# Will this change to a Trainium2 kernel pass its check?

The kernel runs 3 model parts in a row (gemma1b, dsv2, olmo1) on the 8 cores of one Trainium2 chip. It is written with Tile and Bass and kept as a source tree under src/, which a build step joins into one file. The check builds it, runs it in the instruction-level simulator with the race detector on, and compares the outputs with a reference. The source before the change passes.

## The change

~~~diff
--- a/src/common/leave.py
+++ b/src/common/leave.py
@@ -1,10 +1,10 @@
 from src.common.arena import half
-def rows(nc, s, banks, ident, src, tokens, tiles, out, first=()):
+def rows(nc, s, banks, ident, src, tokens, tiles, out, first=(), each=8):
     pe, act, dve = s.pe, s.act, s.dve
     for line, count in first:
         nc.tensor.wait_ge(line.sem, count)
-    for g, at in enumerate(range(0, tiles, 8)):
-        n = min(8, tiles - at)
+    for g, at in enumerate(range(0, tiles, each)):
+        n = min(each, tiles - at)
         for k in range(n):
             last = nc.tensor.transpose(half(banks[g])[:tokens, 128 * k : 128 * k + 128], src(at + k), ident[:, :])
         full = pe.up(last)
--- a/src/dsv2/output.py
+++ b/src/dsv2/output.py
@@ -3,9 +3,9 @@
 from src.dsv2.config import OWN, SPLIT
 HALF = 128 * SPLIT
 def rows(env, m, half, every, place):
-    c, bank, nat = env.c, env.banks[2 + half], (m.nat0, m.nat1)[half]
-    with env.lanes.section("dsv2.rows", [m.y1t, c.ident, nat, bank]) as s:
-        leave.rows(env.nc, s, [bank], c.ident, lambda k: m.y1t[:, SPLIT * half + k, :], OWN, SPLIT, nat)
+    c, banks, nat = env.c, env.banks[2:4], (m.nat0, m.nat1)[half]
+    with env.lanes.section("dsv2.rows", [m.y1t, c.ident, nat, *banks]) as s:
+        leave.rows(env.nc, s, banks, c.ident, lambda k: m.y1t[:, SPLIT * half + k, :], OWN, SPLIT, nat, each=SPLIT // 2)
     env.nc.scalar.dma_start(place(every[half])(0), nat[:OWN, :])
 def buffers(env):
     return [env.nc.dram_tensor(f"y1_all{half}", [8 * OWN, HALF], BF16) for half in range(2)]
--- a/src/olmo1/plan.py
+++ b/src/olmo1/plan.py
@@ -7,6 +7,7 @@
     "wv": (W + 138752, [128, 16, 256], BF16),
     "wo0": (W + 112384, [128, 8, 256], BF16),
     "wo1": (W + 146944, [128, 8, 256], BF16),
+    "pause": (W + 112384, [128, 1024], BF16),
     "mean": (A + 3264, [128, 6], F32),
     "cen": (A + 2496, [128, 16, 6], F32),
     "cg": (A + 2880, [128, 16, 6], F32),
@@ -14,6 +15,7 @@
     "rs": (A + 20704, [128, 8], F32),
     "h": (A + 20512, [128, 16, 6], BF16),
     "hall": (A + 13280, [128, 8, 16, 6], BF16),
+    "hp": (A + 17504, [128, 16, 48], BF16),
     "qk": (A + 14816, [128, 192], BF16),
     "turned": (A + 15200, [128, 192], F32),
     "qr": (A + 15968, [128, 192], BF16),
--- a/src/olmo1/token.py
+++ b/src/olmo1/token.py
@@ -2,15 +2,16 @@
 from src.olmo1.config import HEADS, PAIRS, SEQS, TILES
 def run(env, m):
     nc, lanes, c, b = env.nc, env.lanes, env.c, env.banks
-    uses = [m.hall, m.wq, m.wk, m.wv, m.qk, m.turned, m.qr, m.vt, m.prod, c.turn64, c.gain, *b[:3]]
+    uses = [m.hall, m.hp, m.wq, m.wk, m.wv, m.qk, m.turned, m.qr, m.vt, m.prod, c.turn64, c.gain, *b[:3]]
     with lanes.section("olmo.token", uses) as s:
         pe, act, dve = s.pe, s.act, s.dve
+        nc.tensor.wait_ge(dve.sem, dve.up(nc.vector.tensor_copy(m.hp[:].rearrange("p n (c t) -> p c n t", c=8), m.hall[:])))
         for i, w in enumerate((m.wq, m.wk, m.wv)):
             bank = b[0] if i < 2 else b[1]
             for h in range(HEADS):
                 at = PAIRS * (i % 2) + SEQS * h
                 for k in range(TILES):
-                    last = nc.tensor.matmul(bank[:, at : at + SEQS], w[:, k, 128 * h : 128 * h + 128], m.hall[:, :, k, :], start=k == 0, stop=k == TILES - 1)
+                    last = nc.tensor.matmul(bank[:, at : at + SEQS], w[:, k, 128 * h : 128 * h + 128], m.hp[:, k, :], start=k == 0, stop=k == TILES - 1)
             if i:
                 full = pe.up(last)
             if i == 1:
--- a/src/schedule.py
+++ b/src/schedule.py
@@ -113,7 +113,7 @@
         r.gather(3, d.y0a[:, FOLDED:, :])
         d_latent.run(env, d)
         r.gather(4, d.lat[:])
-        stream.sent(env.lanes, [g.pause])
+        stream.sent(env.lanes)
         stream.gate()
         stream.run([load] for load in lifts[1:3])
         nc.scalar.preload_act_table_set(GELU)
@@ -147,7 +147,7 @@
         d_attn_out.run(env, d, True)
         r.gather(4, d.h2b0[:])
         r.gather(5, d.h2b1[:])
-        stream.sent(env.lanes, [g.pause, g.pause, g.pause])
+        stream.sent(env.lanes, [g.pause, g.pause])
         env.nc.scalar.preload_act_table_set(SILU)
         d_ffn.lift(env, d)
 def dsv2_ffn(env, d, g, o):
@@ -155,7 +155,7 @@
     stream.gate()
     stream.run(d_layer.lower_loads(env, d))
     more = o_layer.loads(env, o)
-    stream.run((more["k"][:2], more["k"][2:]))
+    stream.run((more["k"][:1], more["k"][1:2]))
     env.nc.scalar.preload_act_table_set(LOG_EXP)
     g_fold.start(env, g, True)
     d_ffn.pack_more(env, d)
@@ -176,7 +176,7 @@
         env.stream.run((more["qkv"][:1], more["qkv"][1:]))
         g_output.own(env, g, y0)
         r.to_rank0(6, g.nat[:48, :], g_output.place(y0))
-        d_ffn.lift_piece(env, d, 3, 6)
+        d_ffn.lift_piece(env, d, 3, 5)
         nc.scalar.preload_act_table_set(LOG_EXP)
         d_fold.first(env, d)
         o_cache.run(env, o, 0)
@@ -185,15 +185,19 @@
         o_entry.finish(env, o)
         r.gather(1, o.h[:])
         r.scatter(5, d.y1t[:, :, 0:6].rearrange("p (s n) t -> p s n t", s=8))
-        env.stream.sent(env.lanes)
+        env.stream.sent(env.lanes, [o.pause, o.pause])
         env.stream.gate()
-        env.stream.run((more["v"], more["wo"]))
+        env.stream.run((more["k"][2:], more["v"], more["wo"]))
         o_scores.prepare(env, o)
+        nc.scalar.preload_act_table_set(SILU)
+        d_ffn.lift_piece(env, d, 5, 6)
+        nc.scalar.preload_act_table_set(LOG_EXP)
+        d_ffn.lower_piece(env, d, 0, 4)
+        o_token.run(env, o)
+        d_ffn.lower_piece(env, d, 4, 9)
+        r.scatter(3, d.partb0[:])
         o_cache.run(env, o, 2)
         o_cache.run(env, o, 3)
-        d_ffn.lower_piece(env, d, 0, 9)
-        o_token.run(env, o)
-        r.scatter(3, d.partb0[:])
         d_ffn.lower_piece(env, d, 9, 14, o_scores.products(env, o, each=4))
         o_scores.weights(env, o)
         d_ffn.lower_piece(env, d, 14, 16)
~~~

## Review

The change moves olmo loads, adds tiles pause and hp, splits the dsv2 output rows over two banks, and reorders the token pass. How does src/schedule.py order the stream, the sections and the DMA calls around these edits?

~~~text
$ cat -n src/schedule.py | sed -n '90,169p'
90	    stream = env.stream
91	    stream.gate()
92	    down0, down1 = g_layer.lower_loads(env, g)
93	    more = d_layer.attention_loads(env, d)
94	    stream.run(([more["w_kv"]], down0, down1, [more["w_q"]], [more["w_lift"]], more["w_o"]))
95	    d_ffn.prepare(env, d.gate0, d.gate1, d.up0)
96	    d_keys.prepare(env, d)
97	    keys = d_layer.fold_kv(env, d, lambda i: range(3 * i - 12, 3 * i - 9) if i >= 4 else ())
98	    queries = d_layer.fold_q(env, d, lambda i: (i - 2,) if 2 <= i < 8 else range(6, 9) if i == 8 else ())
99	    g_ffn.first(env, g, keys, queries)
100	def dsv2_attention(env, d, g, o):
101	    nc, tc, stream = env.nc, env.tc, env.stream
102	    lifts = d_layer.lift_loads(env, d)
103	    with Round(tc, [g.sumsa0[:], g.sumsa1[:], d.yall0[:], d.yall1[:], d.latall[:]]) as r:
104	        r.scatter(0, g.parta0[:])
105	        r.scatter(1, g.parta1[:])
106	        stream.sent(env.lanes)
107	        stream.gate()
108	        stream.batch(lifts[0])
109	        g_ffn.lift_piece(env, g, 0, 4)
110	        nc.scalar.preload_act_table_set(LOG_EXP)
111	        g_fold.run(env, g, False, d.y0a)
112	        r.gather(2, d.y0a[:, :FOLDED, :])
113	        r.gather(3, d.y0a[:, FOLDED:, :])
114	        d_latent.run(env, d)
115	        r.gather(4, d.lat[:])
116	        stream.sent(env.lanes, [g.pause])
117	        stream.gate()
118	        stream.run([load] for load in lifts[1:3])
119	        nc.scalar.preload_act_table_set(GELU)
120	        g_ffn.lift_piece(env, g, 4, 7, banks=(3, 4, 6))
121	        d_ffn.prepare(env, d.up1)
122	        d_ffn.prepare_lower(env, d)
123	        stream.batch(lifts[3])
124	        nc.scalar.preload_act_table_set(LOG_EXP)
125	        d_queries.squares(env, d)
126	        d_queries.products(env, d, 0)
127	        d_queries.products(env, d, 1)
128	        d_queries.turn(env, d)
129	        d_keys.rotary(env, d)
130	        d_keys.run(env, d)
131	    env.nc.gpsimd.tensor_copy(env.c.y0t[:, :, :OWN], d.y0a[:])
132	    d_scores.run(env, d)
133	def dsv2_out(env, d, g, o):
134	    stream = env.stream
135	    with Round(env.tc, [d.sumsx[:], d.sums0[:], d.sums1[:], d.hall2a[:], d.hall2b0[:], d.hall2b1[:], g.sumsb[:]]) as r:
136	        d_mix.start(env, d)
137	        r.scatter(0, d.partx[:])
138	        d_mix.products(env, d, 0)
139	        r.scatter(1, d.part0[:])
140	        d_mix.products(env, d, 1)
141	        r.scatter(2, d.part1[:])
142	        g_ffn.lower_piece(env, g, 0, 4)
143	        d_attn_out.run(env, d, False)
144	        r.gather(3, d.h2a[:])
145	        g_ffn.lower_piece(env, g, 4, 9)
146	        r.scatter(6, g.partb[:])
147	        d_attn_out.run(env, d, True)
148	        r.gather(4, d.h2b0[:])
149	        r.gather(5, d.h2b1[:])
150	        stream.sent(env.lanes, [g.pause, g.pause, g.pause])
151	        env.nc.scalar.preload_act_table_set(SILU)
152	        d_ffn.lift(env, d)
153	def dsv2_ffn(env, d, g, o):
154	    stream = env.stream
155	    stream.gate()
156	    stream.run(d_layer.lower_loads(env, d))
157	    more = o_layer.loads(env, o)
158	    stream.run((more["k"][:2], more["k"][2:]))
159	    env.nc.scalar.preload_act_table_set(LOG_EXP)
160	    g_fold.start(env, g, True)
161	    d_ffn.pack_more(env, d)
162	    g_fold.finish(env, g, True, env.c.y0t)
163	    env.nc.scalar.preload_act_table_set(SILU)
164	    d_ffn.lift_piece(env, d, 0, 3, split=SPLIT)
165	    d_ffn.lower(env, d)
166	    g_output.rows(env, g)
167	def tail(env, g, d, o, outs):
168	    nc, tc = env.nc, env.tc
169	    y0, y1 = g_output.buffer(env), d_output.buffers(env)
~~~

What follows the reordered block in src/schedule.py, and in which order do the sections run after it?

~~~text
$ cat -n src/schedule.py | sed -n '170,245p'
170	    into = [d.sumsa[:], o.hall[:], o.mixall[:], d.sumsb0[:], d.sumsb1[:], o.res[:], y0[:], y1[0][:], y1[1][:], o.rows[:]]
171	    with Round(tc, into) as r:
172	        r.scatter(0, d.parta[:])
173	        env.stream.sent(env.lanes)
174	        env.stream.gate()
175	        more = o_layer.loads(env, o)
176	        env.stream.run((more["qkv"][:1], more["qkv"][1:]))
177	        g_output.own(env, g, y0)
178	        r.to_rank0(6, g.nat[:48, :], g_output.place(y0))
179	        d_ffn.lift_piece(env, d, 3, 6)
180	        nc.scalar.preload_act_table_set(LOG_EXP)
181	        d_fold.first(env, d)
182	        o_cache.run(env, o, 0)
183	        o_entry.start(env, o, d.y1t)
184	        o_cache.run(env, o, 1)
185	        o_entry.finish(env, o)
186	        r.gather(1, o.h[:])
187	        r.scatter(5, d.y1t[:, :, 0:6].rearrange("p (s n) t -> p s n t", s=8))
188	        env.stream.sent(env.lanes)
189	        env.stream.gate()
190	        env.stream.run((more["v"], more["wo"]))
191	        o_scores.prepare(env, o)
192	        o_cache.run(env, o, 2)
193	        o_cache.run(env, o, 3)
194	        d_ffn.lower_piece(env, d, 0, 9)
195	        o_token.run(env, o)
196	        r.scatter(3, d.partb0[:])
197	        d_ffn.lower_piece(env, d, 9, 14, o_scores.products(env, o, each=4))
198	        o_scores.weights(env, o)
199	        d_ffn.lower_piece(env, d, 14, 16)
200	        r.scatter(4, d.partb1[:])
201	        o_scores.flip(env, o)
202	        o_mix.run(env, o)
203	        r.gather(2, o.mix[:])
204	        on_rank0(tc, lambda: g_output.store(env, y0, outs[0], after=r.last_send()))
205	        d_fold.second(env, d, 0)
206	        d_output.rows(env, d, 0, y1, g_output.place)
207	        r.to_rank0(7, d.nat0[:32, :], g_output.place(y1[0]))
208	        on_rank0(tc, lambda: d_output.store(env, y1, 0, outs[1]))
209	        d_fold.second(env, d, 1)
210	        d_output.rows(env, d, 1, y1, g_output.place)
211	        r.to_rank0(8, d.nat1[:32, :], g_output.place(y1[1]))
212	        o_output.project(env, o)
213	        r.to_rank0(9, o.y[:48, :], o_output.place(o.rows))
214	        on_rank0(tc, lambda: (o_output.store_own(env, o, outs[2]), d_output.store(env, y1, 1, outs[1]), o_output.store(env, o, outs[2])))
~~~

Where are sent, gate, run and the pause tiles defined, and where are sent and the pause tiles used, over the whole of src/?

~~~text
$ grep -rnE 'pause|def (sent|gate|run|section|gather|scatter|up)\b|\.sent\(' src
src/olmo1/mix.py:4:def run(env, m):
src/olmo1/cache.py:4:def run(env, m, chunk):
src/olmo1/token.py:3:def run(env, m):
src/gemma1b/mix.py:3:def run(env, m):
src/gemma1b/queries.py:4:def run(env, m):
src/gemma1b/plan.py:33:    "pause": (W + 79744, [128, 1024], BF16),
src/gemma1b/fold.py:4:def run(env, m, second, out):
src/gemma1b/scores.py:4:def run(env, m):
src/gemma1b/attn_out.py:4:def run(env, m):
src/gemma1b/keys.py:5:def run(env, m, t):
src/schedule.py:36:def run(tc, ins, outs, stack):
src/schedule.py:67:        stream.sent(env.lanes)
src/schedule.py:80:        stream.sent(env.lanes)
src/schedule.py:86:        stream.sent(env.lanes, [g.pause])
src/schedule.py:106:        stream.sent(env.lanes)
src/schedule.py:116:        stream.sent(env.lanes, [g.pause])
src/schedule.py:150:        stream.sent(env.lanes, [g.pause, g.pause, g.pause])
src/schedule.py:173:        env.stream.sent(env.lanes)
src/schedule.py:188:        env.stream.sent(env.lanes)
src/common/stream.py:7:    def sent(self, lanes, pause=()):
src/common/stream.py:8:        with lanes.section("sent", list(pause[:1])) as s:
src/common/stream.py:10:            for t in pause:
src/common/stream.py:15:    def gate(self):
src/common/stream.py:29:    def run(self, batches):
src/common/order.py:49:    def up(self, ins):
src/common/order.py:109:    def section(self, name, uses):
src/common/exchange.py:16:    def gather(self, i, mine, pattern="R p n t -> S p R n t"):
src/common/exchange.py:18:    def scatter(self, i, mine, pattern="R p S n t -> S p R n t"):
src/dsv2/latent.py:5:def run(env, m):
src/dsv2/scores.py:3:def run(env, m):
src/dsv2/attn_out.py:5:def run(env, m, second):
src/dsv2/keys.py:21:def run(env, m):
~~~

Line 188 of src/schedule.py is followed by gate and run, and grep placed all three methods in src/common/stream.py; only g.pause existed so far. What does sent wait for, write into the pause tile and signal, and what does gate hold?

~~~text
$ cat -n src/common/stream.py | sed -n '1,60p'
1	class Stream:
2	    DEPTH = 8
3	    def __init__(self, tc):
4	        self.tc, self.turn = tc, 0
5	        self.sems = [tc.alloc_semaphore(f"stream{i}") for i in range(self.DEPTH)]
6	        self.left, self.ticks, self.need = tc.alloc_semaphore("left"), 0, 0
7	    def sent(self, lanes, pause=()):
8	        with lanes.section("sent", list(pause[:1])) as s:
9	            s.pool.up(self.tc.nc.gpsimd.nop())
10	            for t in pause:
11	                self.tc.nc.gpsimd.wait_ge(s.pool.sem, s.pool.n)
12	                s.pool.up(self.tc.nc.gpsimd.memset(t[:], 0.0))
13	            self.tc.nc.gpsimd.nop().then_inc(self.left, 1)
14	        self.ticks += 1
15	    def gate(self):
16	        self.need = self.ticks
17	    def batch(self, *loads, queue=None):
18	        queue = queue or self.tc.nc.sync
19	        sem = self.sems[self.turn % self.DEPTH]
20	        loads = list(loads)
21	        tensors = list({id(load[0]): load[0] for load in loads}.values())
22	        with self.tc.tile_critical(name=f"load{self.turn}", done={(sem, 16 * len(loads)): [t[:] for t in tensors]}):
23	            if self.need:
24	                queue.wait_ge(self.left, self.need)
25	                self.need = 0
26	            for tensor, source, *dst in loads:
27	                queue.dma_start(dst[0] if dst else tensor[:], source).then_inc(sem, 16)
28	        self.turn += 1
29	    def run(self, batches):
30	        for loads in batches:
31	            self.batch(*loads)
32	def pieces(tensor, source, cuts, dst=None):
33	    dst = tensor[:] if dst is None else dst
34	    edges = [0, *cuts, source.shape[1]]
35	    return [(tensor, source[:, a:z, :], dst[:, a:z, :]) for a, z in zip(edges, edges[1:])]
~~~

sent raises left after the memsets of pause on gpsimd, and gate makes the next batch wait for left; the section names pause once. How do section and up in src/common/order.py order engines?

~~~text
$ cat -n src/common/order.py | sed -n '1,80p'
1	ENGINES = {"pe": "tensor", "act": "scalar", "dve": "vector", "pool": "gpsimd"}
2	class Engine:
3	    def __init__(self, engines, line, engine):
4	        self.engines, self.line, self.engine, self.waits = engines, line, engine, []
5	    def wait_ge(self, sem, count):
6	        if self.engines.section:
7	            self.waits.append((sem, count))
8	            self.engines.section.lines[self.line].learn(sem, count)
9	        else:
10	            self.engine.wait_ge(sem, count)
11	    def flush(self):
12	        for sem, count in self.waits:
13	            self.engine.wait_ge(sem, count)
14	        self.waits = []
15	    def __getattr__(self, name):
16	        op = getattr(self.engine, name)
17	        section = self.engines.section
18	        if not section or not callable(op):
19	            return op
20	        def call(*args, **kwargs):
21	            first, self.waits = self.waits[:1], self.waits[1:]
22	            self.flush()
23	            ins = op(*args, **kwargs)
24	            for sem, count in first:
25	                ins.wait_op(sem, count, "sem-ge")
26	            section.lines[self.line].touch(ins, [*args, *kwargs.values()])
27	            return ins
28	        return call if name not in ("lower_ap", "preload_act_table_set") else op
29	class Engines:
30	    def __init__(self, nc):
31	        self.nc, self.section = nc, None
32	        for line, name in ENGINES.items():
33	            setattr(self, name, Engine(self, line, getattr(nc, name)))
34	    def __getattr__(self, name):
35	        return getattr(self.nc, name)
36	class Line:
37	    def __init__(self, section, sem):
38	        self.section, self.sem, self.n = section, sem, 0
39	        self.order, self.open, self.last = {}, [], {}
40	        self.known, self.marks = {}, [{}]
41	    def learn(self, sem, count):
42	        for line in self.section.lines.values():
43	            if line.sem is sem:
44	                seen = {**(line.marks[count] if count <= line.n else {}), line: count}
45	                self.known |= {other: max(n, self.known.get(other, 0)) for other, n in seen.items()}
46	    def touch(self, ins, operands):
47	        self.order[ins.ins.name] = at = len(self.order)
48	        self.open += [(at, x.tensor.name) for x in operands if hasattr(x, "tensor")]
49	    def up(self, ins):
50	        ins.then_inc(self.sem, 1)
51	        self.n += 1
52	        at = self.order.get(ins.ins.name, -1)
53	        self.last |= {name: self.n for i, name in self.open if i <= at}
54	        self.open = [(i, name) for i, name in self.open if i > at]
55	        self.marks.append({**self.known, self: self.n})
56	        return self.n
57	class Section:
58	    def __init__(self, tc, engines, name, sems, uses):
59	        self.tc, self.engines, self.name, self.uses, self.done = tc, engines, name, list(uses), {}
60	        self.lines = {e: Line(self, sems[e]) for e in ENGINES}
61	        self.early = set()
62	    def __enter__(self):
63	        self.pe, self.act, self.dve, self.pool = self.lines.values()
64	        self.ctx = self.tc.tile_critical(name=self.name, done=self.done)
65	        self.ctx.__enter__()
66	        self.engines.section = self
67	        return self
68	    def free(self, line, count, *tensors):
69	        self.done.setdefault((line.sem, count), []).extend(t[:] for t in tensors)
70	        self.early |= {id(t) for t in tensors}
71	    def release(self, *tensors):
72	        for line in self.lines.values():
73	            if line.n:
74	                self.free(line, line.n, *tensors)
75	    def warm(self):
76	        self.pool.up(self.tc.nc.gpsimd.nop())
77	    def tick(self, line):
78	        engine = getattr(self.engines, next(ENGINES[e] for e in ENGINES if self.lines[e] is line))
79	        engine.wait_ge(line.sem, line.n)
80	        line.up(engine.nop())
~~~

Which byte ranges does src/olmo1 place from the bases W and A, and which lie across W+112384 and A+17504?

~~~text
$ grep -rnE '\((W|A|[A-Z]+)( \+ [0-9]+)?, \[128|^ *(W|A|[A-Z]+)(, [A-Z]+)* = [0-9A-Z]' src/olmo1
src/olmo1/config.py:1:WIDTH, TILES, OWN, SEQS = 2048, 16, 6, 48
src/olmo1/config.py:2:HEADS, HEAD, PAST = 2, 128, 128
src/olmo1/config.py:3:PAIRS = HEADS * SEQS
src/olmo1/config.py:4:CHUNK = 24
src/olmo1/config.py:5:HALF = PAST // 2
src/olmo1/config.py:6:SCALE = 0.088388348
src/olmo1/plan.py:4:    "v": (W + 46848, [128, 96, 128], BF16),
src/olmo1/plan.py:5:    "wq": (W + 96000, [128, 16, 256], BF16),
src/olmo1/plan.py:6:    "wk": (W + 104192, [128, 16, 256], BF16),
src/olmo1/plan.py:7:    "wv": (W + 138752, [128, 16, 256], BF16),
src/olmo1/plan.py:8:    "wo0": (W + 112384, [128, 8, 256], BF16),
src/olmo1/plan.py:9:    "wo1": (W + 146944, [128, 8, 256], BF16),
src/olmo1/plan.py:10:    "mean": (A + 3264, [128, 6], F32),
src/olmo1/plan.py:11:    "cen": (A + 2496, [128, 16, 6], F32),
src/olmo1/plan.py:12:    "cg": (A + 2880, [128, 16, 6], F32),
src/olmo1/plan.py:13:    "sq": (A + 20320, [128, 16, 6], BF16),
src/olmo1/plan.py:14:    "rs": (A + 20704, [128, 8], F32),
src/olmo1/plan.py:15:    "h": (A + 20512, [128, 16, 6], BF16),
src/olmo1/plan.py:16:    "hall": (A + 13280, [128, 8, 16, 6], BF16),
src/olmo1/plan.py:17:    "qk": (A + 14816, [128, 192], BF16),
src/olmo1/plan.py:18:    "turned": (A + 15200, [128, 192], F32),
src/olmo1/plan.py:19:    "qr": (A + 15968, [128, 192], BF16),
src/olmo1/plan.py:20:    "vt": (A + 16352, [128, 96], F32),
src/olmo1/plan.py:21:    "prod": (A + 16736, [128, 96], F32),
src/olmo1/plan.py:22:    "s": (A + 17120, [128, 96], F32),
src/olmo1/plan.py:23:    "st": (A + 17504, [128, 16], F32),
src/olmo1/plan.py:24:    "p": (A + 17568, [128, 128], BF16),
src/olmo1/plan.py:25:    "inv": (A + 17824, [128, 96], F32),
src/olmo1/plan.py:26:    "ps": (A + 11520, [128, 128], BF16),
src/olmo1/plan.py:27:    "pt": (A + 11776, [128, 2, 96], BF16),
src/olmo1/plan.py:28:    "new": (A + 18528, [128, 128], F32),
src/olmo1/plan.py:29:    "t": (A + 19040, [128, 96], F32),
src/olmo1/plan.py:30:    "mix": (A + 19424, [128, 2, 48], BF16),
src/olmo1/plan.py:31:    "mixall": (A + 52256, [128, 8, 2, 48], BF16),
src/olmo1/plan.py:32:    "res": (A + 30400, [128, 8, 2, 6], BF16),
src/olmo1/plan.py:33:    "yt": (A + 30592, [128, 96], BF16),
src/olmo1/plan.py:34:    "rows": (A + 7424, [128, 1792], BF16),
src/olmo1/plan.py:35:    "y": (A + 31296, [128, 256], BF16),
~~~

Which ranges do the tiles of dsv2 take, and which lie at the bytes of the new pause and hp?

~~~text
$ grep -rnE '\((W|A|[A-Z]+)( \+ [0-9]+)?, \[|^ *[A-Z]+(, [A-Z]+)* = ' src/dsv2/plan.py
2:TABLE = {
3:    "wkv": (W + 69312, [128, 16, 576], BF16),
4:    "wq": (W + 87744, [128, 16, 384], BF16),
5:    "wqr": (W + 100032, [128, 9, 128], BF16),
6:    "lift": (W + 104128, [128, 4, 512], BF16),
7:    "wo": (W + 108224, [128, 2, 2048], BF16),
8:    "gate0": (W + 116480, [128, 5568], BF16),
9:    "gate1": (W + 127616, [128, 5568], BF16),
10:    "up0": (W, [128, 5568], BF16),
11:    "up1": (W + 11136, [128, 5568], BF16),
12:    "down0": (W + 22272, [128, 6, 1024], BF16),
13:    "down1": (W + 34560, [128, 6, 1024], BF16),
14:    "wkr": (A + 25152, [128, 9, 128], BF16),
15:    "wtmp": (A + 39712, [128, 2, 576], F32),
16:    "y0a": (CONST + 5536, [128, 9, 32], BF16),
17:    "yall0": (W + 138752, [128, 8, 5, 32], BF16),
18:    "yall1": (W + 141312, [128, 8, 4, 32], BF16),
19:    "sqall": (W + 143360, [128, 9, 256], BF16),
20:    "rsq": (A + 53952, [128, 2], F32),
21:    "xga": (A + 13280, [128, 16, 6], F32),
22:    "xgb": (A + 13664, [128, 16, 26], F32),
23:    "sq": (A + 15328, [128, 9, 32], BF16),
24:    "sqa": (A + 15328, [128, 16, 6], BF16),
25:    "sqb": (A + 15520, [128, 16, 26], BF16),
26:    "lv": (A + 13280, [128, 4, 256], BF16),
27:    "rs": (A + 17376, [128, 32], F32),
28:    "lat": (A + 17504, [128, 5, 32], BF16),
29:    "latg": (A + 17824, [128, 4, 32], F32),
30:    "lsq": (A + 18336, [128, 4, 32], BF16),
31:    "lrs": (A + 18592, [128, 32], F32),
32:    "mixa": (A + 18720, [128, 2, 48], BF16),
33:    "mixb": (A + 18912, [128, 2, 208], BF16),
34:    "latall": (A + 29920, [128, 8, 5, 32], BF16),
35:    "q": (A + 32480, [128, 3, 256], BF16),
36:    "kn": (A + 34016, [128, 2, 256], BF16),
37:    "kr": (A + 16352, [128, 2, 256], BF16),
38:    "v": (A + 36064, [128, 2, 256], BF16),
39:    "t": (A + 47008, [128, 2, 256], F32),
40:    "kt": (A + 20736, [128, 2, 256], F32),
41:    "sm": (W + 146944, [128, 4, 256], F32),
(72 lines in all)
~~~

order.py showed per-engine counts, but not the section exit. In bytes, hp takes A+17504 to A+19040 (16*48*2=1536), over st, p, inv and new. Open: these neighbours; pause in wo0; split k loads; banks and counts around moved pieces; row banks. How do lift_piece and lower_piece keep banks and counts between calls?

~~~text
$ cat -n src/dsv2/ffn.py | sed -n '1,80p'
1	from src.common import ffn
2	from src.common.consts import ACT, ALU
3	from src.dsv2.config import FIRST, HIDDEN_ROWS, OWN, SPLIT, TILES
4	TILES_ROWS = list(enumerate(HIDDEN_ROWS))
5	def prepare(env, *tensors):
6	    for t in tensors:
7	        env.nc.gpsimd.memset(t[:, 8 * 684 :], 0.0)
8	def prepare_lower(env, m):
9	    for t in (m.down0, m.down1):
10	        env.nc.gpsimd.memset(t[:, 5, :], 0.0)
11	def _lift(nc, s, m, banks, tiles, hid, moving, columns, split):
12	    return ffn.lift(
13	        nc, s, banks, tiles, TILES,
14	        *(lambda i, k, w=w: w[k // 8][:, 684 * (k % 8) + 128 * i : 684 * (k % 8) + 128 * i + 128] for w in ((m.gate0, m.gate1), (m.up0, m.up1))),
15	        moving,
16	        ACT.Silu, lambda i: m.act[:, i, :], lambda i: hid[: HIDDEN_ROWS[i], i, :], columns, split,
17	    )
18	def _lower(nc, s, m, banks, outs, hid, out, ready, columns, beside=None, halves=None, sent=()):
19	    ffn.lower(
20	        nc, s, banks, outs, 6,
21	        lambda n, k: (m.down0, m.down1)[n // SPLIT][:, k, 128 * (n % SPLIT) : 128 * (n % SPLIT) + 128],
22	        lambda k: hid[:, k, :], ready,
23	        out, columns, lambda bank: bank.rearrange("p (c t) -> p c t", c=8), halves, beside=beside, sent=sent,
24	    )
25	def lift(env, m):
26	    nc, b = env.nc, env.banks
27	    n, last_rows = 8 * FIRST, HIDDEN_ROWS[-1]
28	    with env.lanes.section("dsv2.lift", [m.ha, m.gate0, m.gate1, m.up0, m.up1, m.act, m.hida, *b[:7]]) as s:
29	        pe, act, dve = s.pe, s.act, s.dve
30	        clear = dve.up(nc.vector.memset(m.hida[:, 5, :], 0.0))
31	        tiles = range(len(HIDDEN_ROWS))
32	        def products(into, i, halves, w):
33	            for k in range(8 * halves.start, 8 * halves.stop):
34	                stationary = w[k // 8][:, 684 * (k % 8) + 128 * i : 684 * (k % 8) + 128 * i + 128]
35	                last = nc.tensor.matmul(into, stationary, m.ha[:, k, :], start=k == 0, stop=k == TILES - 1)
36	            return last
37	        for i in tiles:
38	            last = products(b[0][:, n * i : n * i + n], i, slice(0, 2), (m.gate0, m.gate1))
39	        gates = pe.up(last)
40	        for i in tiles:
41	            products(b[1 + i][:, :n], i, slice(0, 1), (m.up0, m.up1))
42	        ups = [pe.up(products(b[1 + i][:, :n], i, slice(1, 2), (m.up0, m.up1))) for i in tiles]
43	        nc.scalar.wait_ge(pe.sem, gates)
44	        lit = m.act[:].rearrange("p a b -> p (a b)")
45	        nc.scalar.activation(lit[:, : 5 * n], b[0][:, : 5 * n], ACT.Silu)
46	        done = act.up(nc.scalar.activation(lit[:last_rows, 5 * n : 6 * n], b[0][:last_rows, 5 * n : 6 * n], ACT.Silu))
47	        nc.vector.wait_ge(act.sem, done)
48	        nc.vector.wait_ge(dve.sem, clear)
49	        for i in tiles:
50	            rows = HIDDEN_ROWS[i]
51	            nc.vector.wait_ge(pe.sem, ups[i])
52	            dve.up(nc.vector.tensor_tensor(m.hida[:rows, i, :], lit[:rows, n * i : n * i + n], b[1 + i][:rows, :n], ALU.mult))
53	def lower(env, m):
54	    nc, b = env.nc, env.banks
55	    with env.lanes.section("dsv2.lower", [m.hida, m.down0, m.down1, m.parta, *b[:4]]) as s:
56	        _lower(nc, s, m, b[:4], range(TILES), m.hida, lambda n: m.parta[:, :, n, :], (), 8 * FIRST, sent=m.parta)
57	def pack(nc, s, m):
58	    return s.dve.up(nc.vector.tensor_copy(m.ha[:].rearrange("p n (c t) -> p c n t", c=8), m.hall2a[:]))
59	def pack_more(env, m):
60	    for hall, out in ((m.hall2b0, m.hb0), (m.hall2b1, m.hb1)):
61	        with env.lanes.section("dsv2.pack_more", [hall, out]) as s:
62	            s.dve.up(env.nc.vector.tensor_copy(out[:].rearrange("p n (c t) -> p c n t", c=8), hall[:]))
63	def lift_piece(env, m, first, last, split=0):
64	    nc, banks = env.nc, env.banks[:6] if split else env.banks[5 : 5 + min(3, last - first)]
65	    with env.lanes.section("dsv2.lift", [m.hb0, m.hb1, m.gate0, m.gate1, m.up0, m.up1, m.act, m.hidb, *banks]) as s:
66	        if last == len(HIDDEN_ROWS):
67	            nc.vector.wait_ge(s.dve.sem, s.dve.up(nc.vector.memset(m.hidb[:, 5, :], 0.0)))
68	        _lift(nc, s, m, banks, TILES_ROWS[first:last], m.hidb, lambda k: (m.hb0, m.hb1)[k // SPLIT][:, k % SPLIT, :], 8 * (OWN - FIRST), split)
69	def lower_piece(env, m, first, last, beside=((), lambda s: None)):
70	    nc, b = env.nc, env.banks
71	    parts, downs = (m.partb0, m.partb1), (m.down0, m.down1)
72	    halves = range(first // SPLIT, (last - 1) // SPLIT + 1)
73	    with env.lanes.section("dsv2.lower", [m.hidb, *(t[h] for t in (downs, parts) for h in halves), *b[5 : 5 + min(3, last - first)], *beside[0]]) as s:
74	        _lower(nc, s, m, b[5:8], range(first, last), m.hidb, lambda n: parts[n // SPLIT][:, :, n % SPLIT, :], (), 8 * (OWN - FIRST), beside[1](s), (SPLIT, *parts) if len(halves) > 1 else None, parts[1] if last == TILES else ())
~~~

Lines 64 and 65 give lift_piece(5, 6) as user of hb0, hb1, gate0 to up1, act, hidb and bank 5; each piece opens its own section. Where in src/dsv2/plan.py do hb0, hb1, act, hidb, ha, partb0 and y1t lie?

~~~text
$ cat -n src/dsv2/plan.py | sed -n '41,100p'
41	    "sm": (W + 146944, [128, 4, 256], F32),
42	    "st": (A + 53888, [128, 16], F32),
43	    "p": (W + 138752, [128, 4, 256], BF16),
44	    "inv": (W + 140800, [128, 2, 256], F32),
45	    "pt": (W + 144896, [128, 2, 2, 256], BF16),
46	    "partx": (A + 37088, [128, 8, 16, 6], BF16),
47	    "part0": (A + 38624, [128, 8, 8, 26], BF16),
48	    "part1": (A + 41952, [128, 8, 8, 26], BF16),
49	    "sumsx": (A + 22848, [128, 8, 16, 6], BF16),
50	    "sums0": (A + 24384, [128, 8, 8, 26], BF16),
51	    "sums1": (A + 27712, [128, 8, 8, 26], BF16),
52	    "x1": (A + 32480, [128, 16, 32], F32),
53	    "h2a": (A + 16352, [128, 16, 6], BF16),
54	    "h2b0": (A + 16544, [128, 8, 26], BF16),
55	    "h2b1": (A + 16960, [128, 8, 26], BF16),
56	    "hall2a": (A + 3328, [128, 8, 16, 6], BF16),
57	    "hall2b0": (A + 4864, [128, 8, 8, 26], BF16),
58	    "hall2b1": (A + 8192, [128, 8, 8, 26], BF16),
59	    "ha": (A + 17504, [128, 16, 48], BF16),
60	    "hb0": (A + 37088, [128, 8, 208], BF16),
61	    "hb1": (A + 40416, [128, 8, 208], BF16),
62	    "act": (A + 34560, [128, 3, 208], F32),
63	    "hida": (A + 19744, [128, 6, 48], BF16),
64	    "hidb": (A, [128, 6, 208], BF16),
65	    "parta": (A + 23232, [128, 8, 16, 6], BF16),
66	    "sumsa": (A + 24768, [128, 8, 16, 6], BF16),
67	    "partb0": (A + 37920, [128, 8, 8, 26], BF16),
68	    "partb1": (A + 41248, [128, 8, 8, 26], BF16),
69	    "sumsb0": (A + 44576, [128, 8, 8, 26], BF16),
70	    "sumsb1": (A + 47904, [128, 8, 8, 26], BF16),
71	    "y1t": (A + 51232, [128, 16, 32], BF16),
72	    "nat0": (A + 23232, [128, 1024], BF16),
73	    "nat1": (A + 20736, [128, 1024], BF16),
74	}
~~~

hp sits where ha sat (A+17504). hb0, hb1, act and hidb (A+0 to 2496, 34560 to 37056, 37088 to 43744) miss the olmo offsets printed so far; unprinted plan lines remain open. Open for hp: st, p, inv and new. Does prepare, which runs before the token pass, write any of these, and who reads them?

~~~text
$ cat -n src/olmo1/scores.py | sed -n '1,75p'
1	from concourse import mybir
2	from src.common.arena import half
3	from src.common.consts import ACT, ALU
4	from src.olmo1.config import CHUNK, HALF, PAIRS, SCALE, SEQS, cached
5	def products(env, m, each=3):
6	    nc, c, b = env.nc, env.c, env.banks
7	    keys = (m.k0, m.k1, m.k2, m.k3)
8	    def steps(s):
9	        for _ in range(12):
10	            yield
11	        nc.tensor.matmul(b[3][:PAIRS, 0:1], m.prod[:, :], c.ones32[:, :], start=True, stop=True)
12	        for pair in range(PAIRS):
13	            chunk, at = divmod(cached(pair), CHUNK)
14	            last = nc.tensor.matmul(b[0][:, pair : pair + 1], keys[chunk][:, at, :], m.qr[:, pair : pair + 1], start=True, stop=True)
15	            if pair % each == each - 1 and pair < PAIRS - 1:
16	                yield
17	        nc.vector.wait_ge(s.pe.sem, s.pe.up(last))
18	        copied = s.dve.up(nc.vector.tensor_copy(m.s[:], b[0][:, :PAIRS]))
19	        for _ in range(5):
20	            yield
21	        nc.tensor.wait_ge(s.dve.sem, copied)
22	        done = s.pe.up(nc.tensor.transpose(b[1][:PAIRS, :128], m.s[:, :], c.ident32[:, :]))
23	        s.free(s.pe, done, b[1], b[3])
24	    return (*keys, m.qr, m.s, m.prod, c.ident32, c.ones32, b[0], b[1], b[3]), steps
25	def weights(env, m):
26	    nc, b = env.nc, env.banks
27	    with env.lanes.section("olmo.weights", [m.st, m.p, m.ps, m.new, b[1], b[3]]) as s:
28	        act, dve = s.act, s.dve
29	        st = lambda i: m.st[:PAIRS, i : i + 1]
30	        a = dve.up(nc.vector.reduce_max(st(0), b[1][:PAIRS, :128], axis=mybir.AxisListType.X))
31	        nc.vector.wait_ge(dve.sem, a)
32	        a = dve.up(nc.vector.tensor_tensor(st(1), st(0), b[3][:PAIRS, 0:1], ALU.max))
33	        nc.vector.wait_ge(dve.sem, a)
34	        a = dve.up(nc.vector.tensor_scalar(st(2), st(1), -SCALE, None, ALU.mult))
35	        nc.scalar.wait_ge(dve.sem, a)
36	        act.up(nc.scalar.activation(m.p[:PAIRS, :], b[1][:PAIRS, :128], ACT.Exp, bias=st(2), scale=SCALE))
37	        e = act.up(nc.scalar.activation(st(3), b[3][:PAIRS, 0:1], ACT.Exp, bias=st(2), scale=SCALE))
38	        nc.vector.wait_ge(act.sem, e)
39	        dve.up(nc.vector.tensor_copy(m.ps[:PAIRS, HALF:], m.p[:PAIRS, :HALF]))
40	        dve.up(nc.vector.tensor_copy(m.ps[:PAIRS, :HALF], m.p[:PAIRS, HALF:]))
41	        dve.up(nc.vector.tensor_copy(m.new[:PAIRS, :], st(3).to_broadcast([PAIRS, 128])))
42	def prepare(env, m):
43	    env.nc.gpsimd.memset(m.pt[:], 0.0)
44	def flip(env, m):
45	    nc, c, b = env.nc, env.c, env.banks
46	    with env.lanes.section("olmo.flip", [m.p, m.ps, m.pt, m.new, c.ident, c.ident32, c.ones, b[2], b[4], b[6]]) as s:
47	        pe, act, dve = s.pe, s.act, s.dve
48	        flipped = pe.up(nc.tensor.transpose(half(b[2])[:, :PAIRS], m.p[:PAIRS, :], c.ident[:PAIRS, :PAIRS]))
49	        flopped = pe.up(nc.tensor.transpose(half(b[6])[:, :PAIRS], m.ps[:PAIRS, :], c.ident[:PAIRS, :PAIRS]))
50	        nc.tensor.matmul(b[4][:, :PAIRS], m.new[:PAIRS, :], c.ident32[:PAIRS, :PAIRS], start=True, stop=True)
51	        nc.vector.wait_ge(pe.sem, flipped)
52	        nc.scalar.wait_ge(pe.sem, flopped)
53	        for h in range(2):
54	            rows, cols = slice(64 * h, 64 * h + 64), slice(SEQS * h, SEQS * h + SEQS)
55	            plain = dve.up(nc.vector.tensor_copy(m.pt[rows, h, cols], half(b[2])[rows, cols]))
56	            other = act.up(nc.scalar.copy(m.pt[rows, 1 - h, cols], half(b[6])[rows, cols]))
57	        nc.tensor.wait_ge(dve.sem, plain)
58	        nc.tensor.wait_ge(act.sem, other)
59	        for j in range(2):
60	            last = nc.tensor.matmul(b[4][:, 128 : 128 + PAIRS], c.ones[:, :], m.pt[:, j, :], start=j == 0, stop=j == 1)
61	        pe.up(last)
~~~

prepare memsets pt (A+11776 to A+12160), outside hp; st, p, ps and new are written in weights, after the token pass, so hp destroys none of them. The cache passes for chunks 2 and 3 now follow the token pass. Which tiles do the cache and mix sections use, and where are k0 to k3 placed and loaded?

~~~text
$ grep -rnE 'section\(|uses = |f"|\*\*|"k|def loads|getattr|return|range\(|keys|_loads|wait_ge\([a-z.]+, ([0-9]|dve.n|s.dve.n)' src/olmo1
src/olmo1/mix.py:6:    with env.lanes.section("olmo.mix", [m.v, m.pt, m.vt, m.t, m.inv, m.mix, b[4], b[5]]) as s:
src/olmo1/mix.py:8:        both = lambda ap: ap.rearrange("p (h q) -> p h q", h=2)
src/olmo1/mix.py:9:        for q in range(SEQS):
src/olmo1/mix.py:10:            for j in range(2):
src/olmo1/mix.py:24:        s.free(dve, dve.up(nc.vector.tensor_tensor(m.mix[:].rearrange("p h t -> p (h t)"), m.t[:], m.inv[:], ALU.mult)), m.mix)
src/olmo1/config.py:10:    return (8 * token + core) * HEADS + h
src/olmo1/output.py:6:    with lanes.section("olmo.project", [m.mixall, m.wo0, m.wo1, m.res, m.yt, m.y, c.ident, b[6], b[7]]) as s:
src/olmo1/output.py:7:        for n in range(2):
src/olmo1/output.py:8:            for r in range(8):
src/olmo1/output.py:9:                for h in range(2):
src/olmo1/output.py:13:        wide = lambda ap: ap.rearrange("p (n r t) -> p r n t", n=2, r=8)
src/olmo1/output.py:16:        for n in range(2):
src/olmo1/output.py:21:    return lambda r: every[:SEQS, 256 * (r - 1) : 256 * r]
src/olmo1/output.py:23:    env.nc.sync.dma_start(out.rearrange("(j c) d -> c j d", c=8)[:, :, 0:256], m.y[:SEQS, :])
src/olmo1/output.py:25:    env.nc.sync.dma_start(out.rearrange("(j c) d -> c j d", c=8)[:, :, 256:], m.rows[:SEQS, :])
src/olmo1/layer.py:2:def loads(env, m):
src/olmo1/layer.py:3:    rows = lambda name: env.ins["olmo1_" + name].rearrange("(k p) n -> p k n", p=128)
src/olmo1/layer.py:4:    cache = lambda name: env.ins["olmo1_" + name].rearrange("b h (s j) e -> (h s) b (j e)", j=2)
src/olmo1/layer.py:5:    wide = lambda t: t[:].rearrange("p (b x) e -> p b (x e)", x=2)
src/olmo1/layer.py:6:    k, wo = cache("k_past"), rows("w_o")
src/olmo1/layer.py:7:    return {
src/olmo1/layer.py:8:        "k": [(t, k[:, CHUNK // 2 * i : CHUNK // 2 * (i + 1), :], wide(t)) for i, t in enumerate((m.k0, m.k1, m.k2, m.k3))],
src/olmo1/plan.py:3:    **{f"k{i}": (W + 71424 + 6144 * i, [128, 24, 128], BF16) for i in range(4)},
src/olmo1/cache.py:6:    keys = (m.k0, m.k1, m.k2, m.k3)[chunk]
src/olmo1/cache.py:7:    with env.lanes.section("olmo.cache", [keys, c.ident, *b]) as s:
src/olmo1/cache.py:10:        for g, at in enumerate(range(0, CHUNK, 8)):
src/olmo1/cache.py:15:            for i in range(8):
src/olmo1/cache.py:16:                end = nc.tensor.transpose(bank[:, 128 * i : 128 * i + 128], keys[:, at + i, :], c.ident[:, :])
src/olmo1/cache.py:18:            order = lambda ap, names: ap.rearrange(f"p ({names} s) -> p b j h s", b=4, j=2, h=2, s=HALF)
src/olmo1/cache.py:19:            dst, got = order(keys[:, at : at + 8, :].rearrange("p n e -> p (n e)"), "b h j"), order(bank[:, :], "b j h")
src/olmo1/scores.py:7:    keys = (m.k0, m.k1, m.k2, m.k3)
src/olmo1/scores.py:9:        for _ in range(12):
src/olmo1/scores.py:12:        for pair in range(PAIRS):
src/olmo1/scores.py:14:            last = nc.tensor.matmul(b[0][:, pair : pair + 1], keys[chunk][:, at, :], m.qr[:, pair : pair + 1], start=True, stop=True)
src/olmo1/scores.py:19:        for _ in range(5):
src/olmo1/scores.py:24:    return (*keys, m.qr, m.s, m.prod, c.ident32, c.ones32, b[0], b[1], b[3]), steps
src/olmo1/scores.py:27:    with env.lanes.section("olmo.weights", [m.st, m.p, m.ps, m.new, b[1], b[3]]) as s:
src/olmo1/scores.py:46:    with env.lanes.section("olmo.flip", [m.p, m.ps, m.pt, m.new, c.ident, c.ident32, c.ones, b[2], b[4], b[6]]) as s:
src/olmo1/scores.py:53:        for h in range(2):
src/olmo1/scores.py:59:        for j in range(2):
(46 lines in all)
~~~

k0 to k3 are separate tiles, W+71424 to W+96000, and the cache section names keys, ident and banks, not qr, vt or prod. The bodies of common leave.rows and ffn.lift are unread. Do their copies follow the variable group size each and the shorter bank lists, or is a size of eight or a bank number fixed?

~~~text
$ grep -rnE 'tokens|full\b|banks\[|len\(banks|enumerate\(|8 \* |1024|512|\bat :|gated?\(|lit\b' src/common
src/common/arena.py:11:        self.banks = [stack.enter_context(nc.psum_tensor(f"bank{i}", [128, 512], F32)) for i in range(8)]
src/common/stream.py:15:    def gate(self):
src/common/tables.py:12:    cols = [8 * (p % 32) + p // 32 + 4 * tile for tile in range(2)]
src/common/setup.py:19:    "key2": (AT + 5120, [128, 8, 32], I32),
src/common/setup.py:40:    for i, name in enumerate(("cos", "sin")):
src/common/setup.py:44:    for i, name in enumerate(("cos", "sin")):
src/common/setup.py:54:            nc.sync.dma_start(t.grow2[at : at + rows, :], ins[name].rearrange("(r d) -> r d", d=128))
src/common/setup.py:58:    for i, name in enumerate(("cos", "sin")):
src/common/setup.py:63:            dve.up(nc.vector.tensor_scalar(c.gain[:, at : at + count], got[:, at - first : at - first + count], added, factor, ALU.add, ALU.mult))
src/common/setup.py:72:    bank = arena.banks[2]
src/common/setup.py:75:            last = nc.tensor.transpose(half(bank)[:, 48 * i : 48 * i + 48], t.own[:48, i, :], c.ident[:48, :48])
src/common/setup.py:79:    bank = arena.banks[2]
src/common/setup.py:84:                last = nc.tensor.transpose(half(bank)[:, at : at + 96], t.query[:96, i, k, :], c.ident[:96, :96])
src/common/setup.py:114:                last = nc.tensor.transpose(half(b[3])[:, 256 * i + 128 * q : 256 * i + 128 * q + 128], t.cs2r[:, i, q, :, :].rearrange("p r d -> p (r d)"), c.ident[:, :])
src/common/setup.py:118:        act.up(nc.scalar.copy(c.sin2[:], half(b[3])[:, 256:512]))
src/common/consts.py:10:    "dsv2_g_a": (40, 16, 0.0, 1.0), "dsv2_g_m": (56, 16, 0.0, D2), "dsv2_g_c": (72, 4, 0.0, math.sqrt(512.0)), "olmo1_g_a": (76, 16, 0.0, D2),
src/common/consts.py:17:    "ident32": (CONST + 512, [128, 128], F32),
src/common/consts.py:18:    "turn32": (CONST + 1024, [128, 128], BF16),
src/common/consts.py:33:EPS = [1152 * 1e-6, 256 * 1e-12, 2048 * 1e-6, 512 * 1e-12, 1e-6]
src/common/leave.py:2:def rows(nc, s, banks, ident, src, tokens, tiles, out, first=()):
src/common/leave.py:6:    for g, at in enumerate(range(0, tiles, 8)):
src/common/leave.py:9:            last = nc.tensor.transpose(half(banks[g])[:tokens, 128 * k : 128 * k + 128], src(at + k), ident[:, :])
src/common/leave.py:10:        full = pe.up(last)
src/common/leave.py:11:        dst, got = out[:tokens, 128 * at : 128 * (at + n)], half(banks[g])[:tokens, : 128 * n]
src/common/leave.py:13:            nc.vector.wait_ge(pe.sem, full)
src/common/leave.py:16:            nc.scalar.wait_ge(pe.sem, full)
src/common/ffn.py:2:def lift(nc, s, banks, tiles, depth, gate, up, moving, act_fn, act, hidden, columns, split=0, between=None):
src/common/ffn.py:4:    ring, counts, fulls = 3 if split else len(banks), [], {}
src/common/ffn.py:7:            last = nc.tensor.matmul(bank[: w(m, k).shape[-1], at : at + columns], w(m, k), moving(k), start=k == 0, stop=k == depth - 1)
src/common/ffn.py:9:    if split:
src/common/ffn.py:10:        for ks in (range(split), range(split, depth)):
src/common/ffn.py:11:            for i, (m, _) in enumerate(tiles[:ring]):
src/common/ffn.py:12:                products(banks[2 * i], 0, gate, m, ks)
src/common/ffn.py:13:                last = products(banks[2 * i + 1], 0, up, m, ks)
src/common/ffn.py:16:    for i, (m, rows) in enumerate(tiles):
src/common/ffn.py:17:        wide = split and i < ring
src/common/ffn.py:18:        bank, second = (banks[2 * i], banks[2 * i + 1]) if wide else (banks[i % ring],) * 2
src/common/ffn.py:30:        lit = sc.up(nc.scalar.activation(act(i % ring)[:rows, :columns], bank[:rows, :columns], act_fn))
src/common/ffn.py:31:        nc.vector.wait_ge(sc.sem, lit)
src/common/ffn.py:32:        counts.append(dve.up(nc.vector.tensor_tensor(hidden(m), act(i % ring)[:rows, :columns], second[:rows, at : at + columns], ALU.mult)))
(57 lines in all)
~~~

leave.rows lines 9 and 11 follow at and n, and lift takes ring from len(banks) and act by i % ring, so neither shorter group breaks an index. Open: how the arena orders tiles over shared bytes, the body of token.py, and other plans at hp's bytes. Does the changed kernel pass?

## Verdict

1. The change splits the dsv2 rows, adds pause and hp, delays k2 and k3, and moves the last lift piece, the token pass and two cache passes.
2. Rows: four transposes go to each bank; leave.py line 11 sets the slices for the copy, 128*n columns at 128*at. Both banks and nat are in the section.
3. Streams: stream.py raises left once per sent, after the memsets, so gate counts hold. cache.run 0 and 1 name one key tile each, k0 and k1, loaded earlier.
4. pause (W+112384 to 114432) lies inside wo0, past wk's end (112384) and before gate0 (116480). wo0 is loaded afterwards; the tile-level order between them was not read, so it is open and likely holds.
5. hp (A+17504 to 19040) covers st, p and new, first written in weights after the token pass; prepare writes pt at A+11776. ha's reader, dsv2.lift, is earlier. Gemma's plan was not read.
6. Late lift: hb0/hb1 (A+37088 to 43744), act (34560 to 37056) and hidb (0 to 2496) miss the printed olmo tiles. partb0 overlaps hb0, but lower_piece follows the lift.
7. Cache after token: its section uses keys, ident and banks, not qr, vt or prod. hp keeps the (c t) column order, and the matmuls wait for the copy.
8. The heaviest risk is the shared bytes of hp and pause; no printed line makes it fire, so a pass is likely.

Forecast: passes.

## The check

~~~text
tile_stack_gemma1b_dsv2_olmo1.py: 48 modules, 1987 lines
Relative error of output 0 in the simulator: 5.159e-03
Relative error of output 1 in the simulator: 6.776e-03
Relative error of output 2 in the simulator: 7.658e-03
1 passed
~~~

## What the pass rests on

The run passed, and no message explains why. In the new token pass, the PE waits for the DVE copy into hp, and that wait is the candidate to remove. What stands before and after it in src/olmo1/token.py, and does any other wait cover the read of hp?

~~~text
$ cat -n src/olmo1/token.py | sed -n '1,45p'
1	from src.common.consts import ALU
2	from src.olmo1.config import HEADS, PAIRS, SEQS, TILES
3	def run(env, m):
4	    nc, lanes, c, b = env.nc, env.lanes, env.c, env.banks
5	    uses = [m.hall, m.hp, m.wq, m.wk, m.wv, m.qk, m.turned, m.qr, m.vt, m.prod, c.turn64, c.gain, *b[:3]]
6	    with lanes.section("olmo.token", uses) as s:
7	        pe, act, dve = s.pe, s.act, s.dve
8	        nc.tensor.wait_ge(dve.sem, dve.up(nc.vector.tensor_copy(m.hp[:].rearrange("p n (c t) -> p c n t", c=8), m.hall[:])))
9	        for i, w in enumerate((m.wq, m.wk, m.wv)):
10	            bank = b[0] if i < 2 else b[1]
11	            for h in range(HEADS):
12	                at = PAIRS * (i % 2) + SEQS * h
13	                for k in range(TILES):
14	                    last = nc.tensor.matmul(bank[:, at : at + SEQS], w[:, k, 128 * h : 128 * h + 128], m.hp[:, k, :], start=k == 0, stop=k == TILES - 1)
15	            if i:
16	                full = pe.up(last)
17	            if i == 1:
18	                nc.scalar.wait_ge(pe.sem, full)
19	                qk = act.up(nc.scalar.copy(m.qk[:], b[0][:, : 2 * PAIRS]))
20	        nc.tensor.wait_ge(act.sem, qk)
21	        swapped = pe.up(nc.tensor.matmul(b[2][:, : 2 * PAIRS], c.turn64[:, :], m.qk[:, :], start=True, stop=True))
22	        nc.scalar.wait_ge(pe.sem, full)
23	        act.up(nc.scalar.copy(m.vt[:], b[1][:, :PAIRS]))
24	        nc.vector.wait_ge(pe.sem, swapped)
25	        t = dve.up(nc.vector.tensor_scalar(m.turned[:], b[2][:, : 2 * PAIRS], c.gain[:, 93:94], None, ALU.mult))
26	        nc.vector.wait_ge(act.sem, qk)
27	        nc.vector.wait_ge(dve.sem, t)
28	        t = dve.up(nc.vector.scalar_tensor_tensor(m.qr[:], b[0][:, : 2 * PAIRS], c.gain[:, 92:93], m.turned[:], ALU.mult, ALU.add))
29	        nc.vector.wait_ge(dve.sem, t)
30	        dve.up(nc.vector.tensor_tensor(m.prod[:], m.qr[:, :PAIRS], m.qr[:, PAIRS:], ALU.mult))
~~~

At the exit of a section, how does src/common/order.py derive which counts release the tiles in uses?

~~~text
$ cat -n src/common/order.py | sed -n '80,125p'
80	        line.up(engine.nop())
81	    def _users(self, name):
82	        users = [(line, line.last[name]) for line in self.lines.values() if name in line.last]
83	        users = users or [(line, line.n) for line in self.lines.values() if line.n]
84	        for line, n in users:
85	            if all(line.marks[n].get(other, 0) >= m for other, m in users):
86	                return [(line, n)]
87	        return users
88	    def __exit__(self, *exc):
89	        self.engines.section = None
90	        if exc[0] is None:
91	            for name in ENGINES.values():
92	                getattr(self.engines, name).flush()
93	            named = set(self.done)
94	            for t in self.uses:
95	                for line, n in self._users(t[:].tensor.name) if id(t) not in self.early else ():
96	                    while (line.sem, n) in named and n < line.n:
97	                        n += 1
98	                    self.done.setdefault((line.sem, n), []).append(t[:])
99	            for line in self.lines.values():
100	                assert not line.open, (self.name, line.open)
101	                if line.n:
102	                    self.done.setdefault((line.sem, line.n), [])
103	        return self.ctx.__exit__(*exc)
104	class Lanes:
105	    RING = 4
106	    def __init__(self, tc, engines):
107	        self.tc, self.engines, self.turn = tc, engines, 0
108	        self.sets = [{e: tc.alloc_semaphore(f"lane_{e}{i}") for e in ENGINES} for i in range(self.RING)]
109	    def section(self, name, uses):
110	        sems = self.sets[self.turn % self.RING]
111	        self.turn += 1
112	        return Section(self.tc, self.engines, name, sems, uses)
~~~

token.py lines 8 and 14 answer it: the PE reads hp in the first matmul, and the wait on line 8 is the one between it and the DVE copy; line 20 comes after. Line.touch records names and adds no wait. What does the check report when the copy stays and this wait goes?

In src/olmo1/token.py, line 8 makes the PE wait for the DVE copy that packs hall into hp, and the matmuls on line 14 read hp. Before the change they read hall, so the PE needed no such wait. The section orders hp against earlier sections, but inside it each engine runs freely. Without the wait the PE likely reads hp before the copy has written it, while its bytes (A+17504) still hold what an older tile such as ha left there, and the read check should reject the read.

~~~diff
--- a/src/olmo1/token.py
+++ b/src/olmo1/token.py
@@ -5,7 +5,7 @@
     uses = [m.hall, m.hp, m.wq, m.wk, m.wv, m.qk, m.turned, m.qr, m.vt, m.prod, c.turn64, c.gain, *b[:3]]
     with lanes.section("olmo.token", uses) as s:
         pe, act, dve = s.pe, s.act, s.dve
-        nc.tensor.wait_ge(dve.sem, dve.up(nc.vector.tensor_copy(m.hp[:].rearrange("p n (c t) -> p c n t", c=8), m.hall[:])))
+        dve.up(nc.vector.tensor_copy(m.hp[:].rearrange("p n (c t) -> p c n t", c=8), m.hall[:]))
         for i, w in enumerate((m.wq, m.wk, m.wv)):
             bank = b[0] if i < 2 else b[1]
             for h in range(HEADS):
~~~

The build should pass and the run should stop at an olmo.token matmul with a bad read of hp ("potentially conflicting with" or "uninitialized"). A RaceCondition between the DVE write and the PE read is the less likely message.

~~~text
tile_stack_gemma1b_dsv2_olmo1.py: 48 modules, 1987 lines
E   concourse.bass_interp.WorkerFailure: Worker process crashed during simulation: 1 (exit code 1), 2 (exit code 1), 3 (exit code 1), 4 (exit code 1), 5 (exit code 1), 6 (exit code 1), 7 (exit code 1), 8 (exit code 1)
E   Worker 1 raised RuntimeError: Attempt to read data for sbuf tensor timed_kernel/olmo_hp_265 (id: 178) accessed memory that's potentially conflicting with
E     - timed_kernel/dsv2_ha_232 (debug: Some(OpDebugInfo(OpDebugInfoData { op_name: None, tensorizer_id: None, filename: Some("tile_stack_gemma1b_dsv2_olmo1.py"), lineno: Some(22), bass_funcname: Some("common_arena__Arena.lay"), kernel_name: Some("test_tile_stack_gemma1b_dsv2_olmo1:timed_kernel"), 
E    [len(self.mem_ids) = 210]
E   caused by RuntimeError: in instruction I-3083: OpDebugInfo(OpDebugInfoData { op_name: None, tensorizer_id: None, filename: Some("tile_stack_gemma1b_dsv2_olmo1.py"), lineno: Some(87), bass_funcname: Some("common_order__Engine.__getattr__.<locals>.call"), kernel_name: Some("test_tile_stack_gemma1b_dsv2_olmo1:timed_kernel"), 
E   (The other workers' errors are in this exception's `raised`, and on stderr.)
1 failed
~~~

## Why

In src/olmo1/token.py, line 8 copies hall into hp on the DVE and makes the PE wait on dve.sem before the matmuls on line 14 read hp. With the copy kept and that wait removed, the build still finished, but worker 1 stopped on a read of olmo_hp whose bytes potentially conflicted with dsv2_ha; both tiles are placed at A+17504. With the wait, the changed kernel passed. The runs do not isolate the other edits: the pause memsets, the split key loads, the two row banks, and the moved lift, lower and cache pieces. To carry away: in these runs, naming hp in the section's uses did not by itself put the PE's reads after the DVE's copy, while the version with the wait held.

Read before the verdict: src/schedule.py:90-169, src/schedule.py:170-245, src/common/stream.py:1-60, src/common/order.py:1-80, src/dsv2/ffn.py:1-80, src/dsv2/plan.py:41-100, src/olmo1/scores.py:1-75.
